# Will this change to a Trainium2 kernel pass its check?

The kernel runs 3 model parts in a row (ditxl, bertb, codegen350) on the 8 cores of one Trainium2 chip. It is written with Tile and Bass and kept as a source tree under src/, which a build step joins into one file. The check builds it, runs it in the instruction-level simulator with the race detector on, and compares the outputs with a reference. The source before the change passes.

## The change

~~~diff
--- a/src/bertb/ff.py
+++ b/src/bertb/ff.py
@@ -51,8 +51,6 @@
         dve.tensor_tensor(t.b_r[:, f, :], out, t.b_x1b[:, f, :], ALU.add).then_inc(s.bd_dve, 1)
 def ln(k):
     t, s = k.t, k.s
-    k.pe.wait_ge(s.ck_act, 6)
-    k.pe.wait_ge(s.ck_dve, 6)
     m = Norm(t.b_r[:], t.b_rb[:], t.b_c[:], t.b_sq[:], t.b_rstd[:], t.b_t[:], t.eps5[:], c.D, STATS, (s.bd_pe, s.bd_dve, s.bd_act), {"pe": 2, "dve": 1, "act": 0})
     norm(k, m, 2, t.b_y[:], t.b_cols[:, c.G_M : c.G_M + 6], t.b_cols[:, c.B_M : c.B_M + 6])
 
--- a/src/bertb/heads.py
+++ b/src/bertb/heads.py
@@ -3,7 +3,7 @@
 from src.bertb import qkv
 from src.ditxl.config import NT as N
 BASE = dict(pe=4 * N + 2, max=2 * N, row=2, exp=2 * N, pv=2, mix=4)
-def run(k):
+def run(k, before, fill):
     t, s, pe = k.t, k.s, k.pe
     a = attn.Heads(c.NT, c.E, c.AUG, c.SCALE, qkv.BANKS, (6, 7), (t.b_qT0, t.b_qT1), (t.b_kT0, t.b_kT1), t.b_vA, t.b_pT, t.b_nmax, t.b_rec, t.b_mix, BASE)
     pe.wait_ge(s.bq_act, 2)
@@ -13,6 +13,7 @@
             qkv.turn_v(k)
             pe.wait_ge(s.bq_act, 4)
         attn.s_tile(k, a, 0, i), attn.maximum(k, a, 0, i)
+    before()
     pe.wait_ge(s.up_act, 10)
-    attn.second_half(k, a)
+    attn.second_half(k, a, fill)
 
--- a/src/codegen350/keys.py
+++ b/src/codegen350/keys.py
@@ -8,23 +8,28 @@
 def key_t(k, b):
     v, i = tile(k, b)
     return v[:, i, :, :].rearrange("p h e -> p (h e)")
-def turn(k, g, bank):
-    s, pe, engine = k.s, k.pe, (k.act, k.dve)[g % 2]
-    first = c.GROUP * g
+ORDER = (6, 7, 8, 9, 10, 11, 0, 1, 2, 3, 4, 5)
+BANKS = (0, 6, 7)
+def turn(k, r):
+    s, pe, engine = k.s, k.pe, (k.act, k.dve)[r % 2]
+    first = c.GROUP * ORDER[r]
     v, i = tile(k, first)
     if i == 0:
         n = c.KEYS[first // c.PIECE]
         pe.wait_ge(k.ring[n % RING], 16 * (n // RING + 1))
-    if g >= 3:
-        pe.wait_ge((s.ck_act, s.ck_dve)[(g - 3) % 2], (g - 3) // 2 + 1)
-    ps = k.bank(bank, dt=BF)
+    if r >= 3:
+        pe.wait_ge((s.ck_act, s.ck_dve)[(r - 3) % 2], (r - 3) // 2 + 1)
+    ps = k.bank(BANKS[r % 3], dt=BF)
     for b in range(c.GROUP):
         last = pe.transpose(ps[:, 128 * b : 128 * b + 128], v[:, i + b, :, :].rearrange("p h e -> p (h e)"), k.t.ident[:])
     last.then_inc(s.ck_pe, 1)
-    engine.wait_ge(s.ck_pe, g + 1)
+    engine.wait_ge(s.ck_pe, r + 1)
     out, src = v[:, i : i + c.GROUP, :, :].rearrange("p b h e -> p b (h e)"), ps.rearrange("p (b n) -> p b n", n=128)
     if engine is k.act:
         engine.copy(out, src).then_inc(s.ck_act, 1)
     else:
         engine.tensor_copy(out, src).then_inc(s.ck_dve, 1)
+def turned(k, engine, n):
+    engine.wait_ge(k.s.ck_act, n // 2)
+    engine.wait_ge(k.s.ck_dve, n // 2)
 
--- a/src/codegen350/qkv.py
+++ b/src/codegen350/qkv.py
@@ -3,7 +3,6 @@
 from src.common.norm_t import Norm, affine, center, mean_pe, scaled, variance
 from src.common.stream import RING
 from src.codegen350 import config as c
-from src.codegen350.rot import ROT
 BANKS = {"q": 0, "k": 4, "v": 5, "qr": 1, "kr": 2}
 STATS = (6, 7)
 def hand_over(k):
@@ -39,8 +38,6 @@
         dve.wait_ge(s.cq_pe, i + 1)
         dve.tensor_copy(out[:], k.bank(BANKS[n])[:, : c.B]).then_inc(s.cq_dve, 1)
         pe.wait_ge(s.cq_dve, 2 + i)
-        if i == 0:
-            pe.wait_ge(s.cr_dve, ROT)
         pe.matmul(k.bank(BANKS[n + "r"])[:, : c.B], t.c_rot[:], out[:], start=True, stop=True).then_inc(s.cq_pe, 1)
     act.wait_ge(s.cq_pe, 3)
     act.copy(t.c_v[:], k.bank(BANKS["v"])[:, : c.B]).then_inc(s.cq_act, 1)
--- a/src/common/attn.py
+++ b/src/common/attn.py
@@ -82,15 +82,18 @@
     dve.reciprocal(a.rec[:], o[:, :, a.e : a.e + 1]).then_inc(s.at_mix, 1)
     dve.wait_ge(s.at_mix, a.b["mix"] + 2 * h + 1)
     dve.tensor_mul(a.mix[:, :, a.e * h : a.e * h + a.e], o[:, :, : a.e], a.rec[:].to_broadcast([128, n, a.e])).then_inc(s.at_mix, 1)
-def second_half(k, a):
-    n = a.n
+def second_half(k, a, fill=()):
+    n, fill = a.n, iter(fill)
+    more = lambda: next(fill, lambda: None)()
     row(k, a, 0)
     empty_row(k, a, 0, k.act)
     for i in range(n):
         s_tile(k, a, 1, i)
         maximum(k, a, 1, i)
+        more()
         t_tile(k, a, 0, i)
         exp(k, a, 0, i)
+        more()
         if i:
             pv(k, a, 0, i - 1)
     row(k, a, 1)
@@ -100,6 +103,7 @@
     for i in range(n):
         t_tile(k, a, 1, i)
         exp(k, a, 1, i)
+        more()
         if i:
             pv(k, a, 1, i - 1)
     pv(k, a, 1, n - 1)
--- a/src/common/kernel.py
+++ b/src/common/kernel.py
@@ -5,13 +5,13 @@
 BF, F32 = mybir.dt.bfloat16, mybir.dt.float32
 ALU, ACT, AX = mybir.AluOpType, mybir.ActivationFunctionType, mybir.AxisListType
 class Kernel:
-    def __init__(self, tc, ins, outs, sems, plan, slab, psum):
+    def __init__(self, tc, ins, outs, sems, plan, psum):
         nc = tc.nc
         self.tc, self.nc, self.ins, self.outs = tc, nc, ins, outs
         self.pe, self.act, self.dve, self.pool, self.sp = nc.tensor, nc.scalar, nc.vector, nc.gpsimd, nc.sync
         self.s = SimpleNamespace(**{n: tc.alloc_semaphore(n) for n in sems})
         self.t = place_all(nc, plan)
-        self.slab, self.psum = slab, psum
+        self.psum = psum
         self.ring = [getattr(self.s, n) for n in STREAM]
     def bank(self, b, n=1, dt=F32):
         v = self.psum[:, b * BANK : (b + n) * BANK]
--- a/src/common/sems.py
+++ b/src/common/sems.py
@@ -11,5 +11,5 @@
 CODEGEN350 = (
     "rows_c cr_pe cr_dve ck_pe ck_act ck_dve x_hand_c cl_pe cl_dve cl_act cq_pe cq_dve cq_act cs_pe cs_dve cs_act cf_pe cf_act cf_dve x_part x_out"
 ).split()
-NAMES = ["su_pool", "su_dve", "sent", "sent_ff", "sent0", "own0", "at_pe", "at_max", "at_row", "at_exp", "at_pv", "at_mix", *DITXL, *BERTB, *CODEGEN350, *STREAM]
+NAMES = ["su_pool", "su_dve", "end", "sent", "sent_ff", "sent0", "own0", "at_pe", "at_max", "at_row", "at_exp", "at_pv", "at_mix", *DITXL, *BERTB, *CODEGEN350, *STREAM]
 
--- a/src/ditxl/ln1.py
+++ b/src/ditxl/ln1.py
@@ -13,20 +13,20 @@
 def turn(k, j):
     t, s, pe = k.t, k.s, k.pe
     pe.wait_ge(s.ln_nm, j + 1)
-    if j >= 3:
-        pe.wait_ge(s.ln_ev, j - 2)
-        pe.wait_ge(s.ln_evd, j - 2)
-    slot, xh = k.bank(2 * (j % 3), 2, BF), t.d_xh[:, j % 3, :].rearrange("n (p f) -> n p f", f=c.KC)
+    if j >= 2:
+        pe.wait_ge(s.ln_ev, j - 1)
+        pe.wait_ge(s.ln_evd, j - 1)
+    slot, xh = k.bank(3 * (j % 2), 3), t.d_xh[:, j % 3, :].rearrange("n (p f) -> n p f", f=c.KC)
     for f in range(c.KC):
-        at = 128 * f if f < 5 else 1024 + 128 * (f - 5)
-        last = pe.transpose(slot[:, at : at + 128], xh[:, :, f], t.ident[:])
+        last = pe.matmul(slot[:, 128 * f : 128 * f + 128], xh[:, :, f], t.ident[:], start=True, stop=True)
     last.then_inc(s.ln_tp, 1)
 def empty(k, j):
     t, s, act, dve = k.t, k.s, k.act, k.dve
-    slot = k.bank(2 * (j % 3), 2, BF)
+    slot = k.bank(3 * (j % 2), 3)[:, : 128 * c.KC].rearrange("p (f n) -> p f n", n=128)
     out = t.d_xT[:, :, 128 * j : 128 * j + 128]
     act.wait_ge(s.ln_tp, j + 1)
-    act.copy(out[:, 0:5, :], slot[:, 0:640].rearrange("p (f n) -> p f n", n=128)).then_inc(s.ln_ev, 1)
+    act.copy(out[:, 0:4, :], slot[:, 0:4, :])
+    act.copy(out[:, 8, :], slot[:, 8, :]).then_inc(s.ln_ev, 1)
     dve.wait_ge(s.ln_tp, j + 1)
-    dve.tensor_copy(out[:, 5:9, :], slot[:, 1024:1536].rearrange("p (f n) -> p f n", n=128)).then_inc(s.ln_evd, 1)
+    dve.tensor_copy(out[:, 4:8, :], slot[:, 4:8, :]).then_inc(s.ln_evd, 1)
 
--- a/src/main.py
+++ b/src/main.py
@@ -1,7 +1,7 @@
 from concourse import mybir
 from src.common.kernel import Kernel
 from src.common.sems import NAMES
-from src.plan import PLAN, SLAB
+from src.plan import PLAN
 from src.schedule import program
 ALL = ("core_a", "core_b", "hbm")
 def input_shard_spec():
@@ -22,7 +22,7 @@
     return spec
 def tile_stack_ditxl_bertb_codegen350_kernel(tc, ins, outs):
     nc = tc.nc
-    with nc.sbuf_tensor("slab", [128, SLAB // 2], mybir.dt.bfloat16) as slab, nc.psum_tensor("banks", [128, 4096], mybir.dt.float32) as psum:
-        k = Kernel(tc, ins, outs, NAMES, PLAN, slab, psum)
+    with nc.psum_tensor("banks", [128, 4096], mybir.dt.float32) as psum:
+        k = Kernel(tc, ins, outs, NAMES, PLAN, psum)
         program(k)
 
--- a/src/plan.py
+++ b/src/plan.py
@@ -32,9 +32,10 @@
 K3, end = c.key(k3_at, 3, "oproj")
 PLAN = CONST + D_COLS + B_COLS + C_CONSTS + EARLY + D_FF + B_FF + C_VALUES + C_WEIGHTS + MIDDLE + B_OVER_WO + B_OVER_FF
 PLAN += C_WO + ROWS + B_ACTS + B_FIRST + C_ACTS + K0 + K1 + K2 + K3
-SLAB = END - BASE
-FREE = SLAB - end
+FREE = END - BASE - end
 assert values_end <= b_ff_at and k0_end <= MIDDLE_AT and weights_end <= k0_at and over_wo_end <= ff_at and wo_end <= ROWS_AT
 assert c_acts_end <= k2_at and acts_end <= FIRST_AT, (c_acts_end - k2_at, acts_end - FIRST_AT)
 assert FREE >= 0, FREE
+BEFORE = ("c_row", "c_cs", "c_one", "c_csc", "c_swap")
+LAST = {n for n, *_ in C_CONSTS + C_VALUES + C_WEIGHTS + C_WO + C_ACTS + K0 + K1 + K2 + K3 if n not in BEFORE} | {"ident", "ones", "eps5", "b_cols"}
 
--- a/src/schedule.py
+++ b/src/schedule.py
@@ -8,9 +8,10 @@
 from src.codegen350 import keys, rot, scores
 from src.codegen350 import load as cload
 from src.codegen350 import qkv as cqkv
+from src import stream_order as stream
+from src.plan import LAST
 from src.common import exchange, setup
 from src.ditxl import columns, down, heads, ln1, load, mod, oproj, out, own, qkv, stats, up
-from src.stream_order import stream
 BF = mybir.dt.bfloat16
 def start(k):
     k.act.preload_act_table_set("exp_and_others")
@@ -53,32 +54,41 @@
     down.total(k, 0, 1), bqkv.hand_over(k, 1)
     up.up(k, 1, 0)
     down.total(k, 0, 2)
+    up.up(k, 1, 1)
 def bertb(k):
     bqkv.fixed(k)
     boproj.residual(k)
     bqkv.products(k), bqkv.empty(k)
-    up.up(k, 1, 1), up.up(k, 1, 2)
-    bheads.run(k)
+    bheads.run(k, lambda: up.up(k, 1, 2), [lambda m=m: down.down(k, 1, m, m + 1) for m in range(9)])
     boproj.send_mix(k, 8)
+    k.pe.wait_ge(k.s.at_mix, 8)
+    for r in range(4):
+        keys.turn(k, r)
     rot.ranks(k), rot.masks(k)
-    down.down(k, 1, 0, 9)
-    out.rows(k, 0)
+    keys.turned(k, k.pe, 4)
     boproj.project(k), boproj.ln(k)
     down.residual(k, 1)
     for p in range(3):
         down.total(k, 1, p)
-    out.rows(k, 1)
+    out.rows(k, 0), out.rows(k, 1)
     ff.up(k), ff.residual(k)
-    rot.rotation(k, 0)
-    k.pe.wait_ge(k.s.cr_dve, 22)
-    for g in range(keys.GROUPS):
-        keys.turn(k, g, (0, 6, 7)[g % 3])
-    ff.down(k), ff.ln(k)
+    for r in range(4, 8):
+        keys.turn(k, r)
+    ff.down(k)
+    keys.turned(k, k.pe, 8)
+    ff.ln(k)
     cqkv.hand_over(k)
     bout.rows(k)
+    rot.rotation(k, 1)
+    k.pe.wait_ge(k.s.br_act, 1)
+    k.pe.wait_ge(k.s.bd_act, 5)
+    for r in range(8, 12):
+        keys.turn(k, r)
 def codegen350(k):
     cqkv.zero(k)
+    keys.turned(k, k.pe, 12)
     cqkv.ln(k)
+    k.pe.wait_ge(k.s.cr_dve, rot.ROT)
     cqkv.products(k)
     scores.scores(k), scores.maximum(k)
     cff.up(k)
@@ -87,21 +97,26 @@
     scores.values(k)
     cff.share(k), cff.finish(k)
 def program(k):
-    tc, nc = k.tc, k.nc
+    tc, nc, s, t = k.tc, k.nc, k.s, k.t
     k.y0, k.y1 = nc.dram_tensor("y0_rows", [768, 1152], BF), nc.dram_tensor("y1_rows", [384, 768], BF)
-    with tc.tile_critical(name="layers"):
-        stream(k)
+    def store(*pairs):
+        for arm in tc.SwitchCoreId([mybir.EngineType.SP], n=128):
+            if arm.logical % 8 == 0:
+                for out, src in pairs:
+                    nc.sync.dma_start(out, src)
+    with tc.tile_critical(name="ditxl_bertb"):
+        stream.before_codegen(k)
         start(k)
         ditxl(k)
         bertb(k)
+        exchange.wait_rank0(k, k.sp, [s.x_y0_0, s.x_y0_1], 2)
+    store((k.outs[0][:, :], k.y0[:, :]))
+    with tc.tile_critical(name="codegen350", done={(s.end, 1): [v[:] for n, v in vars(t).items() if n in LAST] + [k.psum[:]]}):
+        stream.in_codegen(k)
         codegen350(k)
-        k.dve.wait_ge(k.s.x_out, exchange.RECV)
-        k.pool.wait_ge(k.s.sent, 17 * exchange.SENT)
-        k.pool.wait_ge(k.s.sent_ff, 6 * exchange.SENT)
-        exchange.wait_rank0(k, k.sp, [k.s.x_y0_0, k.s.x_y0_1, k.s.x_y1_0], 3)
-    for arm in tc.SwitchCoreId([mybir.EngineType.SP], n=128):
-        if arm.logical % 8 == 0:
-            nc.sync.dma_start(k.outs[0][:, :], k.y0[:, :])
-            nc.sync.dma_start(k.outs[1][:, :], k.y1[:, :])
-            nc.sync.dma_start(k.outs[2].rearrange("t (r f) -> t r f", r=8), k.t.c_y[:])
+        exchange.wait_rank0(k, k.sp, [s.x_y1_0], 3)
+        k.pool.wait_ge(s.x_out, exchange.RECV)
+        k.pool.wait_ge(s.sent, 17 * exchange.SENT)
+        k.pool.memset(t.c_nm[:], 0.0).then_inc(s.end, 1)
+    store((k.outs[1][:, :], k.y1[:, :]), (k.outs[2].rearrange("t (r f) -> t r f", r=8), t.c_y[:]))
 
--- a/src/stream_order.py
+++ b/src/stream_order.py
@@ -2,7 +2,7 @@
 from src.codegen350 import load as g
 from src.common.exchange import RECV
 from src.ditxl import load as d
-def stream(k):
+def before_codegen(k):
     s, wait = k.s, k.sp.wait_ge
     d.first(k)
     d.second(k)
@@ -25,6 +25,8 @@
     wait(s.sent_ff, 96)
     g.qkv(k)
     g.values(k, 0), g.values(k, 1)
+def in_codegen(k):
+    s, wait = k.s, k.sp.wait_ge
     wait(s.x_hand_c, RECV)
     g.values(k, 2), g.values(k, 3)
     wait(s.bu_pe, 3)
~~~

## Review

No result has been printed yet; the diff moves waits, PSUM banks and stores across several files, with the top order in src/schedule.py. What order of stages does src/schedule.py hold before the change, stage by stage?

~~~text
$ cat -n src/schedule.py | sed -n '1,80p'
1	from concourse import mybir
2	from src.bertb import ff, qkv as bqkv
3	from src.bertb import heads as bheads
4	from src.bertb import load as bload
5	from src.bertb import oproj as boproj
6	from src.bertb import out as bout
7	from src.codegen350 import ff as cff
8	from src.codegen350 import keys, rot, scores
9	from src.codegen350 import load as cload
10	from src.codegen350 import qkv as cqkv
11	from src.common import exchange, setup
12	from src.ditxl import columns, down, heads, ln1, load, mod, oproj, out, own, qkv, stats, up
13	from src.stream_order import stream
14	BF = mybir.dt.bfloat16
15	def start(k):
16	    k.act.preload_act_table_set("exp_and_others")
17	    setup.constants(k)
18	    qkv.fixed(k)
19	    load.rows(k)
20	    bload.rows(k)
21	    cload.rows(k)
22	    stats.own(k, 6)
23	    mod.silu(k, 7)
24	    k.act.preload_act_table_set("natural_log_exp_and_others")
25	    mod.first(k, 7)
26	    columns.columns(k, 4)
27	    columns.second_biases(k)
28	    stats.columns(k, 6)
29	    for j in range(7):
30	        if j < 6:
31	            ln1.scale(k, j), ln1.turn(k, j)
32	        if j:
33	            ln1.empty(k, j - 1)
34	        if j == 2:
35	            mod.first_total(k, 7)
36	    mod.apply_first(k)
37	def ditxl(k):
38	    heads.run(k)
39	    mod.second_total(k, 0)
40	    oproj.send_mix(k)
41	    own.own_rows(k, 2)
42	    bqkv.columns(k, 6)
43	    for u in range(2):
44	        oproj.project(k, u)
45	        oproj.ln2(k, u)
46	        oproj.send_h2(k, u)
47	    for p in range(3):
48	        up.up(k, 0, p)
49	    down.residual(k, 0)
50	    down.down(k, 0, 0, 7)
51	    down.total(k, 0, 0), bqkv.hand_over(k, 0)
52	    down.down(k, 0, 7, 9)
53	    down.total(k, 0, 1), bqkv.hand_over(k, 1)
54	    up.up(k, 1, 0)
55	    down.total(k, 0, 2)
56	def bertb(k):
57	    bqkv.fixed(k)
58	    boproj.residual(k)
59	    bqkv.products(k), bqkv.empty(k)
60	    up.up(k, 1, 1), up.up(k, 1, 2)
61	    bheads.run(k)
62	    boproj.send_mix(k, 8)
63	    rot.ranks(k), rot.masks(k)
64	    down.down(k, 1, 0, 9)
65	    out.rows(k, 0)
66	    boproj.project(k), boproj.ln(k)
67	    down.residual(k, 1)
68	    for p in range(3):
69	        down.total(k, 1, p)
70	    out.rows(k, 1)
71	    ff.up(k), ff.residual(k)
72	    rot.rotation(k, 0)
73	    k.pe.wait_ge(k.s.cr_dve, 22)
74	    for g in range(keys.GROUPS):
75	        keys.turn(k, g, (0, 6, 7)[g % 3])
76	    ff.down(k), ff.ln(k)
77	    cqkv.hand_over(k)
78	    bout.rows(k)
79	def codegen350(k):
80	    cqkv.zero(k)
~~~

The schedule calls up.up for half 1 at lines 54 and 60, and the change moves the two calls of line 60. Which banks and semaphore counts do the up products of half 1 use?

~~~text
$ cat -n src/ditxl/up.py | sed -n '1,24p'
1	from src.common import exchange
2	from src.common.kernel import ACT
3	from src.common.stream import RING
4	from src.ditxl import config as c
5	BANKS = (1, 2, 3, 6, 7)
6	def up(k, u, p):
7	    t, s, pe, act = k.t, k.s, k.pe, k.act
8	    if p == 0 and u == 0:
9	        pe.wait_ge(k.ring[c.WUP % RING], 16 * (c.WUP // RING + 1))
10	    elif p == 0:
11	        pe.wait_ge(s.up_act, 5)
12	    pe.wait_ge(getattr(s, f"x_h2_{u}{p}"), exchange.RECV)
13	    for m, n in enumerate(c.CHUNKS):
14	        for j in range(3 * p, 3 * p + 3):
15	            last = pe.matmul(k.bank(BANKS[m])[:n, :384], t.d_wup[:, j, 128 * m : 128 * m + n], t.d_h2a[:, u, :, j, :], start=j == 0, stop=j == c.KC - 1)
16	        if p == c.PIECES - 1:
17	            last.then_inc(s.up_pe, 1)
18	    if p < c.PIECES - 1:
19	        return
20	    if u == 1:
21	        act.wait_ge(s.dn_pe, 9)
22	    for m, n in enumerate(c.CHUNKS):
23	        act.wait_ge(s.up_pe, 5 * u + m + 1)
24	        act.activation(t.d_hid[:n, m, :], k.bank(BANKS[m])[:n, :384], ACT.Gelu_apprx_tanh, bias=t.d_cols[:n, c.B_UP + m : c.B_UP + m + 1]).then_inc(s.up_act, 1)
~~~

The schedule runs up.up(k, 1, 1) and up.up(k, 1, 2) ahead of bheads.run at lines 60 to 61, and up.py holds banks 1, 2, 3, 6, 7 from p 0 until the Gelu at line 24. Which banks do the attention tiles of common/attn.py use?

~~~text
$ cat -n src/common/attn.py | sed -n '1,80p'
1	from src.common.kernel import ACT, ALU, AX
2	class Heads:
3	    def __init__(self, n, e, aug, scale, slots, o_banks, qT, kT, vA, pT, nmax, rec, mix, base):
4	        self.n, self.e, self.aug, self.scale, self.slots, self.o_banks = n, e, aug, scale, slots, o_banks
5	        self.qT, self.kT, self.vA, self.pT, self.nmax, self.rec, self.mix = qT, kT, vA, pT, nmax, rec, mix
6	        self.b = base
7	def slot(k, a, r):
8	    return k.bank(a.slots[r % 3], 2 if a.n > 4 else 1)
9	def spans(a):
10	    return [(x, min(512, 128 * a.n - x)) for x in range(0, 128 * a.n, 512)]
11	def s_tile(k, a, h, i):
12	    s, pe, n, b = k.s, k.pe, a.n, a.b
13	    if h == 0 and i >= 3:
14	        pe.wait_ge(s.at_max, b["max"] + i - 2)
15	    elif h == 1 and i == 0:
16	        pe.wait_ge(s.at_max, b["max"] + n - 1)
17	    elif h == 1 and i == 1:
18	        pe.wait_ge(s.at_row, b["row"] + 1)
19	    elif h == 1:
20	        pe.wait_ge(s.at_exp, b["exp"] + i - 1)
21	    r = i if h == 0 else n + 1 + 2 * i
22	    ps = slot(k, a, r)
23	    for x, w in spans(a):
24	        last = pe.matmul(ps[:, x : x + w], a.qT[h][:, 128 * i : 128 * i + 128], a.kT[h][:, x : x + w], start=True, stop=True)
25	    last.then_inc(s.at_pe, 1)
26	def maximum(k, a, h, i):
27	    s, dve, n = k.s, k.dve, a.n
28	    r = i if h == 0 else n + 1 + 2 * i
29	    dve.wait_ge(s.at_pe, a.b["pe"] + r + 1)
30	    dve.reduce_max(a.nmax[:, h * n + i : h * n + i + 1], slot(k, a, r)[:, : 128 * n], axis=AX.X, negate=True).then_inc(s.at_max, 1)
31	def row(k, a, h):
32	    s, pe, n, b = k.s, k.pe, a.n, a.b
33	    r = n if h == 0 else 3 * n + 1
34	    pe.wait_ge(s.at_max, b["max"] + n * (h + 1))
35	    if h == 1:
36	        pe.wait_ge(s.at_exp, b["exp"] + n - 1)
37	    ps = slot(k, a, r)
38	    for i in range(n):
39	        last = pe.matmul(ps[a.aug : a.aug + 1, 128 * i : 128 * i + 128], a.nmax[:, h * n + i : h * n + i + 1], k.t.ident[:], start=True, stop=True)
40	    last.then_inc(s.at_pe, 1)
41	def empty_row(k, a, h, engine):
42	    n = a.n
43	    r = n if h == 0 else 3 * n + 1
44	    engine.wait_ge(k.s.at_pe, a.b["pe"] + r + 1)
45	    out, ps = a.qT[h][a.aug : a.aug + 1, :], slot(k, a, r)[a.aug : a.aug + 1, : 128 * n]
46	    (engine.copy(out, ps) if engine is k.act else engine.tensor_copy(out, ps)).then_inc(k.s.at_row, 1)
47	def t_tile(k, a, h, i):
48	    s, pe, n, b = k.s, k.pe, a.n, a.b
49	    if i == 0:
50	        pe.wait_ge(s.at_row, b["row"] + h + 1)
51	    if h == 0:
52	        pe.wait_ge(s.at_max, b["max"] + n + i)
53	    elif i == 1:
54	        pe.wait_ge(s.at_exp, b["exp"] + n)
55	    elif i >= 3:
56	        pe.wait_ge(s.at_exp, b["exp"] + n + i - 2)
57	    r = n + 2 + 2 * i if h == 0 else 3 * n + 2 + i
58	    ps = slot(k, a, r)
59	    for x, w in spans(a):
60	        last = pe.matmul(ps[:, x : x + w], a.kT[h][:, 128 * i : 128 * i + 128], a.qT[h][:, x : x + w], start=True, stop=True)
61	    last.then_inc(s.at_pe, 1)
62	def exp(k, a, h, i):
63	    s, act, n = k.s, k.act, a.n
64	    r = n + 2 + 2 * i if h == 0 else 3 * n + 2 + i
65	    act.wait_ge(s.at_pe, a.b["pe"] + r + 1)
66	    act.activation(a.pT[:, h, i, :], slot(k, a, r)[:, : 128 * n], ACT.Exp, scale=a.scale).then_inc(s.at_exp, 1)
67	def pv(k, a, h, i):
68	    s, pe, n = k.s, k.pe, a.n
69	    pe.wait_ge(s.at_exp, a.b["exp"] + h * n + i + 1)
70	    w = a.e + 1
71	    o = k.bank(a.o_banks[h])
72	    for j in range(n):
73	        last = pe.matmul(o[:, w * j : w * j + w], a.pT[:, h, i, 128 * j : 128 * j + 128], a.vA[:, i, h, :w], start=i == 0 and j == 0, stop=i == n - 1, skip_group_check=True)
74	    if i == n - 1:
75	        last.then_inc(s.at_pv, 1)
76	def finish(k, a, h):
77	    s, dve, n, w = k.s, k.dve, a.n, a.e + 1
78	    o = k.bank(a.o_banks[h])[:, : n * w].rearrange("p (j w) -> p j w", w=w)
79	    dve.wait_ge(s.at_pv, a.b["pv"] + h + 1)
80	    if h == 1:
~~~

The schedule shows bheads.run between the up and the down products of half 1. Which banks and counts does src/bertb/qkv.py give to the products and their emptying?

~~~text
$ cat -n src/bertb/qkv.py | sed -n '1,69p'
1	from src.common import exchange
2	from src.common.kernel import ACT, ALU, BF
3	from src.common.stream import RING
4	from src.bertb import config as c
5	from src.bertb.load import ROW_DMAS
6	BANKS = (0, 4, 5)
7	def columns(k, bank):
8	    t, s, pe = k.t, k.s, k.pe
9	    pe.wait_ge(s.rows_b, 16 * ROW_DMAS)
10	    for i in (c.BROWS, c.BROWS + 1):
11	        pe.wait_ge(k.ring[i % RING], 16 * (i // RING + 1))
12	    ps = k.bank(bank, dt=BF)[:, : c.ROWS]
13	    pe.transpose(ps, t.b_rows[:], t.ident[: c.ROWS, : c.ROWS]).then_inc(s.bc_pe, 1)
14	    k.dve.wait_ge(s.bc_pe, 1)
15	    k.dve.tensor_copy(t.b_cols[:], ps).then_inc(s.bc_dve, 1)
16	def fixed(k):
17	    t, s, dve = k.t, k.s, k.dve
18	    dve.wait_ge(s.op_act, 12)
19	    for v in (t.b_qT0, t.b_qT1, t.b_kT0, t.b_kT1):
20	        dve.memset(v[64:128, :], 0.0).then_inc(s.bf_dve, 1)
21	    dve.memset(t.b_vA[:, :, :, c.E : c.E + 1], 1.0).then_inc(s.bf_dve, 1)
22	    dve.wait_ge(s.bf_dve, 4)
23	    for v in (t.b_kT0, t.b_kT1):
24	        dve.memset(v[c.AUG : c.AUG + 1, :], 1.0).then_inc(s.bf_dve, 1)
25	def hand_over(k, p):
26	    t, s = k.t, k.s
27	    f = slice(3 * p, 3 * p + 3)
28	    k.pool.wait_ge(s.rd_dve, 1 + 3 * p + 3)
29	    exchange.gather(k, t.b_xa[:, :, f, :], t.d_y[:, 0, f, :], (s.x_hand0, s.x_hand1)[p], "R p k l -> S p R k l")
30	def products(k):
31	    t, s, pe = k.t, k.s, k.pe
32	    for i in range(3):
33	        w = c.WQKV + i
34	        pe.wait_ge(k.ring[w % RING], 16 * (w // RING + 1))
35	    pe.wait_ge(s.rd_dve, 10)
36	    for p in range(2):
37	        pe.wait_ge((s.x_hand0, s.x_hand1)[p], exchange.RECV)
38	        for i in range(3):
39	            ps = k.bank(BANKS[i])[:, : c.T]
40	            for j in range(3 * p, 3 * p + 3):
41	                last = pe.matmul(ps, t.b_wqkv[:, i, j, :], t.b_xa[:, :, j, :], start=j == 0, stop=j == c.KC - 1)
42	            if p == 1:
43	                last.then_inc(s.bq_pe, 1)
44	def empty(k):
45	    t, s, act, dve = k.t, k.s, k.act, k.dve
46	    order = lambda ps: ps.rearrange("p (s i b) -> p i s b", s=8, i=c.NT)
47	    into = lambda out: out.rearrange("p (i s b) -> p i s b", s=8, i=c.NT)
48	    ps = [k.bank(b)[:, : c.T] for b in BANKS]
49	    act.wait_ge(s.bc_dve, 1)
50	    act.wait_ge(s.bf_dve, 7)
51	    dve.wait_ge(s.bc_dve, 1)
52	    dve.wait_ge(s.bf_dve, 7)
53	    act.wait_ge(s.bq_pe, 1)
54	    dve.wait_ge(s.bq_pe, 2)
55	    for h in range(2):
56	        at = slice(64 * h, 64 * h + 64)
57	        act.activation(into((t.b_qT0, t.b_qT1)[h][:64, :]), order(ps[0][at]), ACT.Identity, bias=t.b_cols[:64, c.B_Q + h : c.B_Q + h + 1]).then_inc(s.bq_act, 1)
58	        dve.tensor_scalar(into((t.b_kT0, t.b_kT1)[h][:64, :]), order(ps[1][at]), t.b_cols[:64, c.B_K + h : c.B_K + h + 1], None, ALU.add).then_inc(s.bq_dve, 1)
59	    act.wait_ge(s.bq_pe, 3)
60	    act.copy(into(t.b_vT[:]), order(ps[2])).then_inc(s.bq_act, 1)
61	def turn_v(k):
62	    t, s, pe, act = k.t, k.s, k.pe, k.act
63	    pe.wait_ge(s.bq_act, 3)
64	    ps = k.bank(BANKS[2], dt=BF)[:, : c.T]
65	    for i in range(c.NT):
66	        last = pe.transpose(ps[:, 128 * i : 128 * i + 128], t.b_vT[:, 128 * i : 128 * i + 128], t.ident[:])
67	    last.then_inc(s.bq_pe, 1)
68	    act.wait_ge(s.bq_pe, 4)
69	    act.copy(t.b_vA[:, :, :, : c.E], ps.rearrange("p (i h e) -> p i h e", i=c.NT, h=2)).then_inc(s.bq_act, 1)
~~~

The schedule places down.down(k, 1, 0, 9) after boproj.send_mix, and the change splits it over the heads. Which banks, waits and counts does src/ditxl/down.py have?

~~~text
$ cat -n src/ditxl/down.py | sed -n '1,50p'
1	from src.common import exchange
2	from src.common.kernel import ALU
3	from src.common.stream import RING
4	from src.ditxl import config as c
5	BANKS = ((0, 4, 5), (1, 2, 3))
6	SUM_BANKS = ((0, 4, 5), (1, 2, 3))
7	def down(k, u, first, last_chunk):
8	    t, s, pe, dve = k.t, k.s, k.pe, k.dve
9	    if first == 0:
10	        if u == 0:
11	            for i in (c.WDN, c.WDN + 1):
12	                pe.wait_ge(k.ring[i % RING], 16 * (i // RING + 1))
13	            pe.wait_ge(s.op_act, 12)
14	        else:
15	            pe.wait_ge(s.up_act, 10)
16	            dve.wait_ge(s.sent_ff, 3 * exchange.SENT)
17	    for m in range(first, last_chunk):
18	        if m >= 3:
19	            pe.wait_ge(s.dn_dve, 9 * u + m - 2)
20	        ps = k.bank(BANKS[u][m % 3])[:, :384]
21	        for j, n in enumerate(c.CHUNKS):
22	            if m == 0:
23	                pe.wait_ge(s.up_act, 5 * u + j + 1)
24	            mm = pe.matmul(ps, t.d_wdn[:n, j, 128 * m : 128 * m + 128], t.d_hid[:n, j, :], start=j == 0, stop=j == 4)
25	        mm.then_inc(s.dn_pe, 1)
26	        dve.wait_ge(s.dn_pe, 9 * u + m + 1)
27	        dve.tensor_copy(t.d_part[:, :, m, :], ps.rearrange("p (s l) -> p s l", s=8)).then_inc(s.dn_dve, 1)
28	        if m % 3 == 2:
29	            p = m // 3
30	            k.pool.wait_ge(s.dn_dve, 9 * u + m + 1)
31	            f = slice(m - 2, m + 1)
32	            exchange.scatter(k, t.d_pr[:, u, :, f, :], t.d_part[:, :, f, :], getattr(s, f"x_ff_{u}{p}"), "R p S m l -> S p R m l", s.sent_ff)
33	def residual(k, u):
34	    t, dve = k.t, k.dve
35	    dve.tensor_tensor(t.d_r[:, u], t.d_r[:, u], t.d_mbd[:].unsqueeze(2).to_broadcast([128, c.KC, c.L]), ALU.add).then_inc(k.s.rd_dve, 1)
36	def total(k, u, p):
37	    t, s, pe, dve = k.t, k.s, k.pe, k.dve
38	    ps = k.bank(SUM_BANKS[u][p])[:, : 3 * c.L]
39	    f = slice(3 * p, 3 * p + 3)
40	    pe.wait_ge(getattr(s, f"x_ff_{u}{p}"), exchange.RECV)
41	    pe.wait_ge(s.dn_dve, 9 * u + 7 + p)
42	    for r in range(8):
43	        mm = pe.matmul(ps, t.ident[:], t.d_pr[:, u, r, f, :], start=r == 0, stop=r == 7)
44	    mm.then_inc(s.rd_pe, 1)
45	    dve.wait_ge(s.rd_pe, 3 * u + p + 1)
46	    if p == 0:
47	        dve.wait_ge(s.rd_dve, 10 * u + 1)
48	    for m in range(3):
49	        j = 3 * p + m
50	        dve.scalar_tensor_tensor(t.d_y[:, u, j, :], ps[:, c.L * m : c.L * m + c.L], t.d_mod[:, 3, j : j + 1], t.d_r[:, u, j, :], ALU.mult, ALU.add).then_inc(s.rd_dve, 1)
~~~

The schedule calls bheads.run at line 61, and the diff adds before and fill to it. What does the loop of src/bertb/heads.py look like in full?

~~~text
$ cat -n src/bertb/heads.py | sed -n '1,17p'
1	from src.common import attn
2	from src.bertb import config as c
3	from src.bertb import qkv
4	from src.ditxl.config import NT as N
5	BASE = dict(pe=4 * N + 2, max=2 * N, row=2, exp=2 * N, pv=2, mix=4)
6	def run(k):
7	    t, s, pe = k.t, k.s, k.pe
8	    a = attn.Heads(c.NT, c.E, c.AUG, c.SCALE, qkv.BANKS, (6, 7), (t.b_qT0, t.b_qT1), (t.b_kT0, t.b_kT1), t.b_vA, t.b_pT, t.b_nmax, t.b_rec, t.b_mix, BASE)
9	    pe.wait_ge(s.bq_act, 2)
10	    pe.wait_ge(s.bq_dve, 2)
11	    for i in range(c.NT):
12	        if i == 2:
13	            qkv.turn_v(k)
14	            pe.wait_ge(s.bq_act, 4)
15	        attn.s_tile(k, a, 0, i), attn.maximum(k, a, 0, i)
16	    pe.wait_ge(s.up_act, 10)
17	    attn.second_half(k, a)
~~~

attn.py slots take the banks 0, 4, 5 and output banks 6, 7 of bertb, and down.py takes 1, 2, 3 for half 1, so those sets are disjoint; a remote scatter into d_pr now comes earlier. Open hazards: keys banks 0, 6, 7, ln1 banks, unordered stores. The schedule puts ff.up, ff.down and ff.ln of bertb around the moved key turns. Which banks do those functions write?

~~~text
$ cat -n src/bertb/ff.py | sed -n '1,57p'
1	from src.common.kernel import ACT, ALU
2	from src.common.norm_t import Norm, norm
3	from src.common.stream import RING
4	from src.bertb import config as c
5	UP, DOWN, STATS = (1, 2, 3), (4, 5), (6, 7)
6	PER = c.HC // 3
7	def up(k):
8	    t, s, pe, act = k.t, k.s, k.pe, k.act
9	    pe.wait_ge(s.rows_u, 16)
10	    pe.wait_ge(s.ro_act, 4)
11	    for q in range(3):
12	        out = k.bank(UP[q])[:, : PER * c.L]
13	        for i in range(PER):
14	            m = PER * q + i
15	            if m % 6 == 0:
16	                n = c.WUP[m // 6]
17	                w = (t.b_wup0, t.b_wup1, t.b_wup2, t.b_wup3)[m // 6]
18	                pe.wait_ge(k.ring[n % RING], 16 * (n // RING + 1))
19	            o = out[:, c.L * i : c.L * i + c.L]
20	            pe.matmul(o, t.b_up[:], t.ident[: c.HC, m : m + 1].to_broadcast([c.HC, c.L]), start=True, stop=False)
21	            for j in range(c.KC):
22	                if m == 0:
23	                    pe.wait_ge(s.bo_dve, 7 + j)
24	                last = pe.matmul(o, w[:, j, 128 * (m % 6) : 128 * (m % 6) + 128], t.b_x1[:, j, :], start=False, stop=j == c.KC - 1)
25	        last.then_inc(s.bu_pe, 1)
26	        act.wait_ge(s.bu_pe, q + 1)
27	        act.activation(t.b_hid[:, PER * q : PER * q + PER, :], out.rearrange("p (m l) -> p m l", l=c.L), ACT.Gelu_apprx_tanh).then_inc(s.bu_act, 1)
28	def residual(k):
29	    t, s, dve = k.t, k.s, k.dve
30	    dve.wait_ge(s.bo_dve, 12)
31	    dve.tensor_tensor(t.b_x1b[:], t.b_x1[:], t.b_cols[:, c.B_DOWN : c.B_DOWN + 6].unsqueeze(2).to_broadcast([128, c.KC, c.L]), ALU.add).then_inc(s.bd_dve, 1)
32	def down(k):
33	    t, s, pe, dve = k.t, k.s, k.pe, k.dve
34	    for q in range(3):
35	        pe.wait_ge(s.bu_act, q + 1)
36	        for n in ((0, 1), (2,), (3,))[q]:
37	            n = c.WDN[n]
38	            pe.wait_ge(k.ring[n % RING], 16 * (n // RING + 1))
39	        for f in range(c.KC):
40	            out = k.bank(DOWN[f // 3])[:, c.L * (f % 3) : c.L * (f % 3) + c.L]
41	            for j in range(PER * q, PER * q + PER):
42	                w = (t.b_wdn0, t.b_wdn1, t.b_wdn2, t.b_wdn3)[j // 6]
43	                last = pe.matmul(out, w[:, j % 6, 128 * f : 128 * f + 128], t.b_hid[:, j, :], start=j == 0 and f % 3 == 0, stop=j == c.HC - 1, skip_group_check=True)
44	            if q == 2 and f % 3 == 2:
45	                last.then_inc(s.bd_pe, 1)
46	    dve.wait_ge(s.bd_dve, 1)
47	    for g in range(2):
48	        dve.wait_ge(s.bd_pe, g + 1)
49	        f = slice(3 * g, 3 * g + 3)
50	        out = k.bank(DOWN[g])[:, : 3 * c.L].rearrange("p (f l) -> p f l", l=c.L)
51	        dve.tensor_tensor(t.b_r[:, f, :], out, t.b_x1b[:, f, :], ALU.add).then_inc(s.bd_dve, 1)
52	def ln(k):
53	    t, s = k.t, k.s
54	    k.pe.wait_ge(s.ck_act, 6)
55	    k.pe.wait_ge(s.ck_dve, 6)
56	    m = Norm(t.b_r[:], t.b_rb[:], t.b_c[:], t.b_sq[:], t.b_rstd[:], t.b_t[:], t.eps5[:], c.D, STATS, (s.bd_pe, s.bd_dve, s.bd_act), {"pe": 2, "dve": 1, "act": 0})
57	    norm(k, m, 2, t.b_y[:], t.b_cols[:, c.G_M : c.G_M + 6], t.b_cols[:, c.B_M : c.B_M + 6])
~~~

The diff puts key turns 0 to 3 before boproj.project. Which banks does src/bertb/oproj.py write, and behind which waits?

~~~text
$ cat -n src/bertb/oproj.py | sed -n '1,40p'
1	from src.common import exchange
2	from src.common.kernel import ALU, BF
3	from src.common.norm_t import Norm, norm
4	from src.common.stream import RING
5	from src.bertb import config as c
6	TURN, GROUP, STATS = 0, (4, 5), (6, 7)
7	def residual(k):
8	    t, s, dve = k.t, k.s, k.dve
9	    dve.wait_ge(s.rd_dve, 7)
10	    dve.wait_ge(s.bc_dve, 1)
11	    dve.tensor_tensor(t.b_xb[:], t.d_y[:, 0, : c.KC, :], t.b_cols[:, c.B_O : c.B_O + 6].unsqueeze(2).to_broadcast([128, c.KC, c.L]), ALU.add).then_inc(s.bo_dve, 1)
12	def send_mix(k, at_mix):
13	    k.pool.wait_ge(k.s.at_mix, at_mix)
14	    exchange.scatter(k, k.t.b_mr[:], k.t.b_mix[:], k.s.x_bmix, "R (S b) i f -> S (i b) R f")
15	def project(k):
16	    t, s, pe, dve = k.t, k.s, k.pe, k.dve
17	    ps = k.bank(TURN, dt=BF)[:, : c.KC * c.L].rearrange("p (f l) -> p f l", l=c.L)
18	    pe.wait_ge(s.x_bmix, exchange.RECV)
19	    pe.wait_ge(s.ro_act, 2)
20	    for f in range(c.KC):
21	        last = pe.transpose(ps[:, f, :], t.b_mr[:, f, :], t.ident[: c.L, : c.L])
22	    last.then_inc(s.bo_pe, 1)
23	    dve.wait_ge(s.bo_pe, 1)
24	    dve.tensor_tensor(t.b_mT[:], ps, t.b_cols[:, c.B_V : c.B_V + 6].unsqueeze(2).to_broadcast([128, c.KC, c.L]), ALU.add).then_inc(s.bo_dve, 1)
25	    pe.wait_ge(k.ring[c.WO % RING], 16 * (c.WO // RING + 1))
26	    pe.wait_ge(s.bo_dve, 2)
27	    for g in range(2):
28	        out = k.bank(GROUP[g])[:, : 3 * c.L]
29	        for m in range(3):
30	            f = 3 * g + m
31	            for j in range(c.KC):
32	                last = pe.matmul(out[:, c.L * m : c.L * m + c.L], t.b_wo[:, j, 128 * f : 128 * f + 128], t.b_mT[:, j, :], start=j == 0, stop=j == c.KC - 1)
33	        last.then_inc(s.bo_pe, 1)
34	        dve.wait_ge(s.bo_pe, 2 + g)
35	        f = slice(3 * g, 3 * g + 3)
36	        dve.tensor_tensor(t.b_r[:, f, :], out.rearrange("p (f l) -> p f l", l=c.L), t.b_xb[:, f, :], ALU.add).then_inc(s.bo_dve, 1)
37	def ln(k):
38	    t, s = k.t, k.s
39	    m = Norm(t.b_r[:], t.b_rb[:], t.b_c[:], t.b_sq[:], t.b_rstd[:], t.b_t[:], t.eps5[:], c.D, STATS, (s.bo_pe, s.bo_dve, s.bo_act), {"pe": 3, "dve": 2, "act": 0})
40	    norm(k, m, 2, t.b_x1[:], t.b_cols[:, c.G_A : c.G_A + 6], t.b_cols[:, c.B_A : c.B_A + 6])
~~~

boproj.project makes pe wait for ro_act at 2 on line 19, and the change moves out.rows(k, 0) behind boproj.project. Does src/ditxl/out.py raise ro_act, and does that need pe work that would now stand behind the wait?

~~~text
$ cat -n src/ditxl/out.py | sed -n '1,17p'
1	from src.common import exchange
2	from src.common.kernel import BF
3	from src.ditxl import config as c
4	BANKS = ((0, 4), (1, 2))
5	def rows(k, u):
6	    t, s, pe, act = k.t, k.s, k.pe, k.act
7	    pe.wait_ge(s.rd_dve, 10 * u + 10)
8	    for i, (b, f0, n) in enumerate(((BANKS[u][0], 0, 5), (BANKS[u][1], 5, 4))):
9	        ps = k.bank(b, dt=BF)[: c.L, :]
10	        for f in range(n):
11	            last = pe.transpose(ps[:, 128 * f : 128 * f + 128], t.d_y[:, u, f0 + f, :], t.ident[:])
12	        last.then_inc(s.ro_pe, 1)
13	        act.wait_ge(s.ro_pe, 2 * u + i + 1)
14	        act.copy(t.d_out[:, u, 128 * f0 : 128 * (f0 + n)], ps[:, : 128 * n]).then_inc(s.ro_act, 1)
15	    h = c.HALVES[u]
16	    k.pool.wait_ge(s.ro_act, 2 * u + 2)
17	    exchange.to_rank0(k, lambda r: k.y0[384 * h + c.L * r : 384 * h + c.L * (r + 1), :], t.d_out[:, u, :], (s.x_y0_0, s.x_y0_1)[u])
~~~

The oproj lines showed a wait on ro_act at 2. Where in the whole of src is ro_act raised or awaited, including any other increment that could meet the wait?

~~~text
$ grep -rnE 'ro_act|ro_pe' src
src/ditxl/out.py:12:        last.then_inc(s.ro_pe, 1)
src/ditxl/out.py:13:        act.wait_ge(s.ro_pe, 2 * u + i + 1)
src/ditxl/out.py:14:        act.copy(t.d_out[:, u, 128 * f0 : 128 * (f0 + n)], ps[:, : 128 * n]).then_inc(s.ro_act, 1)
src/ditxl/out.py:16:    k.pool.wait_ge(s.ro_act, 2 * u + 2)
src/common/sems.py:6:    "ro_pe ro_act x_y0_0 x_y0_1"
src/bertb/ff.py:10:    pe.wait_ge(s.ro_act, 4)
src/bertb/oproj.py:19:    pe.wait_ge(s.ro_act, 2)
~~~

ro_act is raised at src/ditxl/out.py line 14 alone, after pe transposes, so pe would wait in boproj.project for its own later work. Is out.rows called, or ro_act reached through getattr, from anywhere besides src/schedule.py?

~~~text
$ grep -rnE 'out\.rows\(|rows\(k|getattr\(|sem_clear|boproj\.project' src
src/ditxl/down.py:32:            exchange.scatter(k, t.d_pr[:, u, :, f, :], t.d_part[:, :, f, :], getattr(s, f"x_ff_{u}{p}"), "R p S m l -> S p R m l", s.sent_ff)
src/ditxl/down.py:40:    pe.wait_ge(getattr(s, f"x_ff_{u}{p}"), exchange.RECV)
src/ditxl/own.py:3:def own_rows(k, bank):
src/ditxl/up.py:12:    pe.wait_ge(getattr(s, f"x_h2_{u}{p}"), exchange.RECV)
src/ditxl/load.py:3:def rows(k):
src/ditxl/out.py:5:def rows(k, u):
src/ditxl/oproj.py:53:        exchange.gather(k, t.d_h2a[:, u, :, f, :], t.d_h2[:, u, f, :], getattr(s, f"x_h2_{u}{p}"), "R p k l -> S p R k l")
src/schedule.py:19:    load.rows(k)
src/schedule.py:20:    bload.rows(k)
src/schedule.py:21:    cload.rows(k)
src/schedule.py:41:    own.own_rows(k, 2)
src/schedule.py:65:    out.rows(k, 0)
src/schedule.py:66:    boproj.project(k), boproj.ln(k)
src/schedule.py:70:    out.rows(k, 1)
src/schedule.py:78:    bout.rows(k)
src/common/kernel.py:15:        self.ring = [getattr(self.s, n) for n in STREAM]
src/build.py:52:            if ours and (n not in self.tree.body or getattr(n, "level", 0)):
src/build.py:85:        at = f"{path_of(self.name)}:{getattr(n, 'lineno', 0)}"
src/build.py:116:            outer = [*a.defaults, *filter(None, a.kw_defaults), *getattr(n, "decorator_list", ())]
src/build.py:117:            outer += [x for x in (*(y.annotation for y in args), getattr(n, "returns", None)) if x]
src/bertb/load.py:4:def rows(k):
src/bertb/out.py:5:def rows(k):
src/codegen350/load.py:3:def rows(k):
~~~

The grep showed out.rows(k, 0) at src/schedule.py line 65 as the source of ditxl row turns for half 0, before boproj.project at line 66, and, besides out.rows(k, 1) at line 70, no other route to ro_act and no sem_clear. Does the changed kernel, which puts boproj.project first, stop on this wait?

## Verdict

1. The change spreads down of half 1 over bertb's attention, moves key turns, widens the ln1 slots, splits the critical section, and moves out.rows(k, 0) from before boproj.project to after the totals of half 1.
2. Row order: src/bertb/oproj.py line 19 makes pe wait for ro_act at 2 before the transposes into bank 0. A grep over src shows one increment of ro_act, src/ditxl/out.py line 14, on act after ro_pe, which pe raises at line 12. Before, schedule.py line 65 queued these transposes ahead of the wait at line 66. Now they stand behind it on pe. The diff leaves oproj.py and ditxl/out.py alone. pe waits for its own later instruction: a cycle on each core.
3. Banks: attention in bertb takes 0, 4, 5, 6, 7; down of half 1 takes 1, 2, 3 after up_act 10. Those sets are disjoint.
4. ff.ln lost its ck waits, but keys.turned(k, k.pe, 8) stands before it.
5. Build: the whole slab removal was not traced through the allocator and stays open at low weight.
6. Still open: remote writes into d_pr, rotation in bank 1, the three-bank ln1 slots, and the y0 store. These weigh less than the cycle in step 2. Result: deadlock.

Forecast: deadlock.

## The check

~~~text
tile_stack_ditxl_bertb_codegen350.py: 42 modules, 1660 lines
E   concourse.bass_interp.DeadlockException: Deadlock detected!
Core 4 deadlocked waiting for Sem163 (ro_act), sem=0 is_ge 2 in I-3696
Core 4 deadlocked waiting for Sem178 (bo_dve), sem=1 is_ge 3 in I-3600
Core 4 deadlocked waiting for Sem177 (bo_pe), sem=0 is_ge 1 in I-3556
Core 4 deadlocked waiting for Sem163 (ro_act), sem=0 is_ge 2 in I-3549
Core 4 deadlocked waiting for Sem160 (rd_pe), sem=3 is_ge 6 in I-1483
(cores stuck: [0, 1, 2, 3, 4, 5, 6, 7]; every core's waits and its program are in check.log)
1 failed
~~~

## Finding the cause

The check stopped on ro_act, sem=0 is_ge 2, on core 4, so the pe wait of oproj.py line 19 is confirmed. If that wait goes and out.rows(k, 0) stays late, bank 4 must be free first: does norm in common/norm_t.py make pe wait until dve has read the bank 4 and 5 products?

~~~text
$ cat -n src/common/norm_t.py | sed -n '1,53p'
1	from src.common.kernel import ACT, ALU
2	class Norm:
3	    def __init__(self, r, rb, c, sq, rstd, t, eps, width, banks, sems, base, sums=None):
4	        self.r, self.rb, self.c, self.sq, self.rstd, self.t, self.eps, self.width = r, rb, c, sq, rstd, t, eps, width
5	        self.banks, self.pe, self.dve, self.act, self.base = banks, *sems, base
6	        self.chunks, self.tokens = r.shape[1], r.shape[2]
7	        self.sums = list(range(self.chunks)) if sums is None else sums
8	def copies(k, m, groups):
9	    n = m.chunks // groups
10	    for g in range(groups):
11	        k.act.wait_ge(m.dve, m.base["dve"] + g + 1)
12	        k.act.copy(m.rb[:, n * g : n * g + n, :], m.r[:, n * g : n * g + n, :]).then_inc(m.act, 1)
13	def mean_pe(k, m, groups):
14	    n = m.chunks // groups
15	    ps = k.bank(m.banks[0])[:, : m.tokens]
16	    for i, j in enumerate(m.sums):
17	        if i < m.chunks and i % n == 0:
18	            k.pe.wait_ge(m.act, m.base["act"] + i // n + 1)
19	        last = k.pe.matmul(ps, k.t.ones[:], m.rb[:, j, :], start=i == 0, stop=i == len(m.sums) - 1)
20	    last.then_inc(m.pe, 1)
21	def center(k, m, groups):
22	    shape = [128, m.chunks, m.tokens]
23	    ps = k.bank(m.banks[0])[:, : m.tokens].unsqueeze(1).to_broadcast(shape)
24	    k.dve.wait_ge(m.pe, m.base["pe"] + 1)
25	    k.dve.wait_ge(m.dve, m.base["dve"] + groups)
26	    k.dve.scalar_tensor_tensor(m.c, ps, 1.0 / m.width, m.r, ALU.mult, ALU.subtract, reverse1=True).then_inc(m.dve, 1)
27	    k.act.wait_ge(m.dve, m.base["dve"] + groups + 1)
28	    k.act.activation(m.sq, m.c, ACT.Square, scale=float(m.width) ** -0.5).then_inc(m.act, 1)
29	def variance(k, m, groups):
30	    ps = k.bank(m.banks[1])[:, : m.tokens]
31	    k.pe.wait_ge(m.act, m.base["act"] + groups + 1)
32	    for i, j in enumerate(m.sums):
33	        last = k.pe.matmul(ps, k.t.ones[:], m.sq[:, j, :], start=i == 0, stop=i == len(m.sums) - 1)
34	    last.then_inc(m.pe, 1)
35	    k.act.wait_ge(m.pe, m.base["pe"] + 2)
36	    k.act.activation(m.rstd, ps, ACT.Ln, bias=m.eps).then_inc(m.act, 1)
37	    k.act.wait_ge(m.act, m.base["act"] + groups + 2)
38	    k.act.activation(m.rstd, m.rstd, ACT.Exp, scale=-0.5).then_inc(m.act, 1)
39	def scaled(k, m, groups):
40	    k.dve.wait_ge(m.act, m.base["act"] + groups + 3)
41	    k.dve.tensor_mul(m.t, m.c, m.rstd.unsqueeze(1).to_broadcast([128, m.chunks, m.tokens])).then_inc(m.dve, 1)
42	def affine(k, m, groups, out, gain, bias, of=None):
43	    k.dve.wait_ge(m.dve, m.base["dve"] + groups + 2)
44	    for j in range(out.shape[1]):
45	        i = j if of is None else of[j]
46	        k.dve.tensor_scalar(out[:, j, :], m.t[:, i, :], gain[:, j : j + 1], bias[:, j : j + 1], ALU.mult, ALU.add).then_inc(m.dve, 1)
47	def norm(k, m, groups, out, gain, bias, of=None):
48	    copies(k, m, groups)
49	    mean_pe(k, m, groups)
50	    center(k, m, groups)
51	    variance(k, m, groups)
52	    scaled(k, m, groups)
53	    affine(k, m, groups, out, gain, bias, of)
~~~

The row copies to rank 0 also move later. Which pool waits and sent counts does src/common/exchange.py add, and can their order matter?

~~~text
$ cat -n src/common/exchange.py | sed -n '1,30p'
1	from concourse.replica_groups import CoreAddress, get_dma_mask_from_physical, logical_to_physical_core_id
2	RECV = 16
3	SENT = 16
4	TO0 = 4
5	def gather(k, every, mine, sem, pattern):
6	    k.pool.remote_dma_broadcast_einops(every, mine, sem, k.s.sent, repeat=pattern)
7	def scatter(k, every, mine, sem, pattern, sent=None):
8	    k.pool.remote_dma_broadcast_einops(every, mine, sem, sent or k.s.sent, rearrange=pattern)
9	def to_rank0(k, dst_of, src, sem):
10	    for arm in k.pool.switch_core_id(n=128):
11	        rank = arm.logical % 8
12	        if rank == 0:
13	            k.pool.dma_start(dst_of(0), src).then_inc(k.s.own0, 16)
14	            continue
15	        here = logical_to_physical_core_id(arm.logical)
16	        there = logical_to_physical_core_id(arm.logical - rank)
17	        mask, engines = get_dma_mask_from_physical(here, there), 0
18	        for bit in range(16):
19	            if mask >> bit & 1 and bin(engines).count("1") < TO0:
20	                engines |= 1 << bit
21	        peer = CoreAddress.from_physical(there)
22	        k.pool.remote_dma(dst_of(rank), src, sem, k.s.sent0, peer.pnc, peer.rid, engines)
23	def wait_rank0(k, engine, sems, sends):
24	    for arm in engine.switch_core_id(n=128):
25	        if arm.logical % 8:
26	            engine.wait_ge(k.s.sent0, sends * TO0)
27	            continue
28	        engine.wait_ge(k.s.own0, 16 * sends)
29	        for sem in sems:
30	            engine.wait_ge(sem, 7 * TO0)
~~~

The log names waits on bo_dve, bo_pe and ro_act but not yet the engines in the printed part. Which engine holds each of the five waits?

~~~text
$ grep -rnE 'Core 4 .*(waiting|I-3696|I-3600|I-3556|I-3549|I-1483)|[Ww]arning|oproj.py:19|engine.*(ro_act|bo_pe|bo_dve)' check.log
17: Core 4 deadlocked waiting for Sem163 (ro_act), sem=0 is_ge 2 in instruction I-3696
18: Core 4 deadlocked waiting for Sem178 (bo_dve), sem=1 is_ge 3 in instruction I-3600
19: Core 4 deadlocked waiting for Sem177 (bo_pe), sem=0 is_ge 1 in instruction I-3556
20: Core 4 deadlocked waiting for Sem163 (ro_act), sem=0 is_ge 2 in instruction I-3549
21: Core 4 deadlocked waiting for Sem160 (rd_pe), sem=3 is_ge 6 in instruction I-1483
27403: I-3970:  PL RemoteDMAHostgenTriggerAnt out=[dt.bfloat16@y0_rows_set+331776:[[1, 1], [1, 55296]]] in=[dt.bfloat16@timed_kernel/d_out_192_set+1152:[[2304, 48], [1, 1152]]] local_sem_update=SyncUpdate(sync_type='semaphore', id=106, ant_name='sent0', update_mode='sem-add-imm', update_value=4, update_reg=None) dma_en
~~~

The printed log gives no engine names for the waits, but norm_t.py lines 8 to 18 show that pe passes mean_pe only after act copies that wait for bo_dve at 3 and 4, the reads of banks 4 and 5; exchange.py adds no wait that needs the old row order. Does the kernel pass once the stale ro_act wait is gone?

The message names ro_act, sem=0 is_ge 2. In src/bertb/oproj.py line 19 pe waits for it before the transposes into bank 0. The increment stands at src/ditxl/out.py line 14, on act behind ro_pe, which pe raises at line 12. The change moved out.rows(k, 0) in src/schedule.py behind boproj.project, so pe waits for transposes that stand later in its own queue. The wait guarded banks 0 and 4 against the row reads of half 0, which now come later. In their place, keys.turned(k, k.pe, 4) frees bank 0 of key turns, and at_mix 8 frees banks 0, 4 and 5 of attention. The rows then reuse bank 0 after bo_dve 2 and bank 4 after the act copies of norm_t.py line 12, which wait at line 11 for dve's reads. ff.up still waits for ro_act at 4.

~~~diff
--- a/src/bertb/oproj.py
+++ b/src/bertb/oproj.py
@@ -16,7 +16,6 @@
     t, s, pe, dve = k.t, k.s, k.pe, k.dve
     ps = k.bank(TURN, dt=BF)[:, : c.KC * c.L].rearrange("p (f l) -> p f l", l=c.L)
     pe.wait_ge(s.x_bmix, exchange.RECV)
-    pe.wait_ge(s.ro_act, 2)
     for f in range(c.KC):
         last = pe.transpose(ps[:, f, :], t.b_mr[:, f, :], t.ident[: c.L, : c.L])
     last.then_inc(s.bo_pe, 1)
~~~

The kernel likely gets past boproj.project and passes, since the rows of half 0 now follow the last reads of banks 0 and 4. If something still fails, it is likely in a part that was not traced, such as the store of y0 or the done list.

~~~text
tile_stack_ditxl_bertb_codegen350.py: 42 modules, 1659 lines
E   concourse.bass_interp.WorkerRaceCondition: Worker process crashed during simulation: 2 (exit code 1), 3 (exit code 1), 4 (exit code 1), 5 (exit code 1), 6 (exit code 1), 7 (exit code 1), 8 (exit code 1)
E   Worker 2 raised bass_rust.SemaphoreRace: Pool (I-4677) increments semaphore 106 from 8 to 12 and is not ordered after SP (I-5006)'s wait for it >= 8, which can be met by Pool (I-3706) (incremented it to 4), Pool (I-3979) (incremented it to 8) and also by Pool (I-3979) (incremented it to 8) and this update: on hardware the wait may pass after either.
E   (The other workers' errors are in this exception's `raised`, and on stderr.)
1 failed
~~~

The ro_act cycle is gone, and the race detector names semaphore 106, which the log line 27403 calls sent0: SP waits for 8 while Pool may raise it from 8 to 12. Where are sent0, own0, to_rank0 and wait_rank0 used in the whole of src?

~~~text
$ grep -rnE 'sent0|own0|to_rank0|wait_rank0|x_y[01]_[01]' src
src/ditxl/out.py:17:    exchange.to_rank0(k, lambda r: k.y0[384 * h + c.L * r : 384 * h + c.L * (r + 1), :], t.d_out[:, u, :], (s.x_y0_0, s.x_y0_1)[u])
src/schedule.py:112:        exchange.wait_rank0(k, k.sp, [s.x_y0_0, s.x_y0_1], 2)
src/schedule.py:117:        exchange.wait_rank0(k, k.sp, [s.x_y1_0], 3)
src/common/exchange.py:9:def to_rank0(k, dst_of, src, sem):
src/common/exchange.py:13:            k.pool.dma_start(dst_of(0), src).then_inc(k.s.own0, 16)
src/common/exchange.py:22:        k.pool.remote_dma(dst_of(rank), src, sem, k.s.sent0, peer.pnc, peer.rid, engines)
src/common/exchange.py:23:def wait_rank0(k, engine, sems, sends):
src/common/exchange.py:26:            engine.wait_ge(k.s.sent0, sends * TO0)
src/common/exchange.py:28:        engine.wait_ge(k.s.own0, 16 * sends)
src/common/sems.py:6:    "ro_pe ro_act x_y0_0 x_y0_1"
src/common/sems.py:9:    "rows_b rows_u bc_pe bc_dve bf_dve x_hand0 x_hand1 bq_pe bq_act bq_dve x_bmix bo_pe bo_dve bo_act bu_pe bu_act bd_pe bd_dve bd_act br_pe br_act x_y1_0"
src/common/sems.py:14:NAMES = ["su_pool", "su_dve", "end", "sent", "sent_ff", "sent0", "own0", "at_pe", "at_max", "at_row", "at_exp", "at_pv", "at_mix", *DITXL, *BERTB, *CODEGEN350, *STREAM]
src/bertb/out.py:15:    exchange.to_rank0(k, lambda r: k.y1[c.L * r : c.L * (r + 1), :], t.b_out[:], s.x_y1_0)
~~~

The third increment of sent0 needs a source line, and bout.rows in src/bertb/out.py runs inside the first section. Does it make the third send, and which waits hold it?

~~~text
$ cat -n src/bertb/out.py | sed -n '1,15p'
1	from src.common import exchange
2	from src.common.kernel import BF
3	from src.bertb import config as c
4	BANK = 0
5	def rows(k):
6	    t, s, pe, act = k.t, k.s, k.pe, k.act
7	    pe.wait_ge(s.bd_dve, 11)
8	    ps = k.bank(BANK, dt=BF)[: c.L, : c.D]
9	    for f in range(c.KC):
10	        last = pe.transpose(ps[:, 128 * f : 128 * f + 128], t.b_y[:, f, :], t.ident[:])
11	    last.then_inc(s.br_pe, 1)
12	    act.wait_ge(s.br_pe, 1)
13	    act.copy(t.b_out[:], ps).then_inc(s.br_act, 1)
14	    k.pool.wait_ge(s.br_act, 1)
15	    exchange.to_rank0(k, lambda r: k.y1[c.L * r : c.L * (r + 1), :], t.b_out[:], s.x_y1_0)
~~~

The schedule text now holds the change. What stands from bout.rows to the end of program in src/schedule.py?

~~~text
$ cat -n src/schedule.py | sed -n '56,122p'
56	    down.total(k, 0, 2)
57	    up.up(k, 1, 1)
58	def bertb(k):
59	    bqkv.fixed(k)
60	    boproj.residual(k)
61	    bqkv.products(k), bqkv.empty(k)
62	    bheads.run(k, lambda: up.up(k, 1, 2), [lambda m=m: down.down(k, 1, m, m + 1) for m in range(9)])
63	    boproj.send_mix(k, 8)
64	    k.pe.wait_ge(k.s.at_mix, 8)
65	    for r in range(4):
66	        keys.turn(k, r)
67	    rot.ranks(k), rot.masks(k)
68	    keys.turned(k, k.pe, 4)
69	    boproj.project(k), boproj.ln(k)
70	    down.residual(k, 1)
71	    for p in range(3):
72	        down.total(k, 1, p)
73	    out.rows(k, 0), out.rows(k, 1)
74	    ff.up(k), ff.residual(k)
75	    for r in range(4, 8):
76	        keys.turn(k, r)
77	    ff.down(k)
78	    keys.turned(k, k.pe, 8)
79	    ff.ln(k)
80	    cqkv.hand_over(k)
81	    bout.rows(k)
82	    rot.rotation(k, 1)
83	    k.pe.wait_ge(k.s.br_act, 1)
84	    k.pe.wait_ge(k.s.bd_act, 5)
85	    for r in range(8, 12):
86	        keys.turn(k, r)
87	def codegen350(k):
88	    cqkv.zero(k)
89	    keys.turned(k, k.pe, 12)
90	    cqkv.ln(k)
91	    k.pe.wait_ge(k.s.cr_dve, rot.ROT)
92	    cqkv.products(k)
93	    scores.scores(k), scores.maximum(k)
94	    cff.up(k)
95	    scores.exps(k)
96	    cff.gelu(k)
97	    scores.values(k)
98	    cff.share(k), cff.finish(k)
99	def program(k):
100	    tc, nc, s, t = k.tc, k.nc, k.s, k.t
101	    k.y0, k.y1 = nc.dram_tensor("y0_rows", [768, 1152], BF), nc.dram_tensor("y1_rows", [384, 768], BF)
102	    def store(*pairs):
103	        for arm in tc.SwitchCoreId([mybir.EngineType.SP], n=128):
104	            if arm.logical % 8 == 0:
105	                for out, src in pairs:
106	                    nc.sync.dma_start(out, src)
107	    with tc.tile_critical(name="ditxl_bertb"):
108	        stream.before_codegen(k)
109	        start(k)
110	        ditxl(k)
111	        bertb(k)
112	        exchange.wait_rank0(k, k.sp, [s.x_y0_0, s.x_y0_1], 2)
113	    store((k.outs[0][:, :], k.y0[:, :]))
114	    with tc.tile_critical(name="codegen350", done={(s.end, 1): [v[:] for n, v in vars(t).items() if n in LAST] + [k.psum[:]]}):
115	        stream.in_codegen(k)
116	        codegen350(k)
117	        exchange.wait_rank0(k, k.sp, [s.x_y1_0], 3)
118	        k.pool.wait_ge(s.x_out, exchange.RECV)
119	        k.pool.wait_ge(s.sent, 17 * exchange.SENT)
120	        k.pool.memset(t.c_nm[:], 0.0).then_inc(s.end, 1)
121	    store((k.outs[1][:, :], k.y1[:, :]), (k.outs[2].rearrange("t (r f) -> t r f", r=8), t.c_y[:]))
~~~

The grep shows three to_rank0 sends: two in ditxl/out.py line 17 and the third in bertb/out.py line 15, run at schedule.py line 81 inside the first section; sent0 and own0 have no other increments. Does a first wait for all three sends remove the race?

The race detector names sent0, semaphore 106: SP waits for 8, and Pool raises it from 8 to 12 without an order after that wait. exchange.py line 22 adds TO0 = 4 per send, and three sends share sent0: two for y0 and one for y1 in bertb/out.py line 15, called at schedule.py line 81. The change split the final wait for 3 sends and added line 112, which waits for 2 sends, 8, while the third send can already be running. Completions of the third can then stand in for those of the second. On rank 0, own0 has the same fault: 32 is awaited while a third increment of 16 may arrive. The third send belongs to the first section too, so a wait for 3 sends, 12 and 48, is the total of the increments and cannot be met early.

~~~diff
--- a/src/schedule.py
+++ b/src/schedule.py
@@ -109,7 +109,7 @@
         start(k)
         ditxl(k)
         bertb(k)
-        exchange.wait_rank0(k, k.sp, [s.x_y0_0, s.x_y0_1], 2)
+        exchange.wait_rank0(k, k.sp, [s.x_y0_0, s.x_y0_1], 3)
     store((k.outs[0][:, :], k.y0[:, :]))
     with tc.tile_critical(name="codegen350", done={(s.end, 1): [v[:] for n, v in vars(t).items() if n in LAST] + [k.psum[:]]}):
         stream.in_codegen(k)
~~~

The semaphore race on sent0 should go, because 12 and 48 need every send. The y0 store still stands ahead of the codegen350 section. The kernel likely passes; what is left to fail is likely the end of that section, where done and the c_y store were not yet exercised by a run.

~~~text
tile_stack_ditxl_bertb_codegen350.py: 42 modules, 1659 lines
Relative error of output 0 in the simulator: 2.426e-03
Relative error of output 1 in the simulator: 5.659e-03
Relative error of output 2 in the simulator: 7.353e-03
1 passed
~~~

The fix was run again with one part left out at a time (lines of the changed kernel):
- src/bertb/oproj.py:19: needed; without it: E   concourse.bass_interp.DeadlockException: Deadlock detected!
- src/schedule.py:112: needed; without it: E   concourse.bass_interp.WorkerRaceCondition: Worker process crashed during simulation: 2 (exit code 1), 3 (exit code 1), 4 (exit code 1), 5 (exit code 1), 6 (exit code 1), 7 (exit code 1), 8 (exit c

## Why

The change moved out.rows(k, 0) behind boproj.project, where pe waited for ro_act at 2. Act raises ro_act in src/ditxl/out.py after pe's row transposes, so pe waited for its own later work. The first run printed core 4 waiting for ro_act at 0, with all eight cores stuck; restoring only that wait brought a deadlock back.

The first try removed that wait alone and left a second fault: the new SP wait for two sends in src/schedule.py, while bertb/out.py makes a third. Pool could raise sent0 from 8 to 12 unordered after SP's wait for 8, a SemaphoreRace. Waiting for three sends passed.

In these runs, the kernel failed with pe's ro_act wait queued ahead of the transposes it needed, or with sent0 awaited below its three-send total beside an unordered third send; it held with neither.

Read before the verdict: src/schedule.py:1-80, src/ditxl/up.py:1-24, src/common/attn.py:1-80, src/bertb/qkv.py:1-69, src/ditxl/down.py:1-50, src/bertb/heads.py:1-17, src/bertb/ff.py:1-57, src/bertb/oproj.py:1-40, src/ditxl/out.py:1-17.
